# Will this change to a Trainium2 kernel pass its check?

The kernel runs 3 model parts in a row (aimv2, helium, llama1b) on the 8 cores of one Trainium2 chip. It is written with Tile and Bass and kept as a source tree under src/, which a build step joins into one file. The check builds it, runs it in the instruction-level simulator with the race detector on, and compares the outputs with a reference. The source before the change passes.

## The change

~~~diff
--- a/src/aimv2/stages.py
+++ b/src/aimv2/stages.py
@@ -83,7 +83,6 @@
         L.ends(A, pe="a_wg a_wu a_hmT1 a_rp00 a_rp01 a_sq0 ones consts", act="a_sil1 a_y0 a_sq0 a_rs0 eps",
                dve="a_y0 a_rs0 a_x1")
     spread(K, 0)
-    spread(K, 1)
 def last_loads(K):
     K.X.settle("mix")
     with K.section("last_loads") as (nc, A, L, W, R):
--- a/src/common/exchange.py
+++ b/src/common/exchange.py
@@ -14,11 +14,11 @@
     def slot(self):
         self.used += 1
         return self.handle.sems[self.used - 1]
-    def move(self, out, src, group="last", **pattern):
+    def move(self, out, src, group="last", alone=False, **pattern):
         arrived = self.slot()
         read, sources = self.groups.get(group) or self.groups.setdefault(group, (self.slot(), []))
         inc = self.handle.remote_dma_broadcast_einops(out, src, remote_sem=arrived, local_sem=read, **pattern)
-        self.handle.wait_inc(arrived, inc, acquire=[out])
+        self.handle.wait_inc(arrived, inc, acquire=[out], block_collective=alone)
         sources.append(src)
     def settle(self, group):
         read, sources = self.groups.pop(group)
--- a/src/helium/stages.py
+++ b/src/helium/stages.py
@@ -34,7 +34,7 @@
 def scout(K):
     with K.section("helium_scout") as (nc, A, L, W, R):
         projection.scout(nc, A, L, R)
-    K.X.move(K.A["h_x3A"][:, :, :, :], K.A["h_x3"][:, :, :], repeat="R p n t -> S p R n t")
+    K.X.move(K.A["h_x3A"][:, :, :, :], K.A["h_x3"][:, :, :], alone=True, repeat="R p n t -> S p R n t")
 def output(K, i):
     with K.section(f"helium_output{i}") as (nc, A, L, W, R):
         projection.block(nc, A, L, R, i)
--- a/src/schedule.py
+++ b/src/schedule.py
@@ -27,6 +27,7 @@
         aimv2.rows(K, 0)
         helium.turn_weights(K, 0)
         helium.mix(K, 0)
+        aimv2.spread(K, 1)
         aimv2.close(K)
         aimv2.rows(K, 1)
         llama.pairs(K, "K")
~~~

## Review

The diff moves aimv2 spread(K, 1) from src/aimv2/stages.py to a new line in src/schedule.py, ahead of aimv2.close, and adds block_collective to a move in src/common/exchange.py. This read of src/schedule.py is to show in which order the stages around the new line are issued.

~~~text
$ cat -n src/schedule.py | sed -n '1,70p'
1	from src.aimv2 import config as a_config
2	from src.aimv2 import stages as aimv2
3	from src.common import consts, kit
4	from src.helium import config as h_config
5	from src.helium import stages as helium
6	from src.llama1b import config as l_config
7	from src.llama1b import stages as llama
8	def run(tc, ins, outs):
9	    K = kit.Kit(tc, ins, (consts.TENSORS, a_config.TENSORS, h_config.TENSORS, l_config.TENSORS),
10	                a_config.RECEIVED + h_config.RECEIVED + l_config.RECEIVED)
11	    with K.exchanges():
12	        aimv2.attention(K)
13	        llama.constants(K)
14	        aimv2.output(K)
15	        aimv2.first_up(K)
16	        aimv2.down(K, 0, 0)
17	        aimv2.down(K, 0, 1)
18	        aimv2.second_up(K)
19	        aimv2.last_loads(K)
20	        aimv2.down(K, 1, 0)
21	        aimv2.down(K, 1, 1)
22	        K.warm(12)
23	        helium.project(K, 0)
24	        helium.turn(K, 0)
25	        helium.scores(K, 0)
26	        helium.divide(K, 0)
27	        aimv2.rows(K, 0)
28	        helium.turn_weights(K, 0)
29	        helium.mix(K, 0)
30	        aimv2.close(K)
31	        aimv2.rows(K, 1)
32	        llama.pairs(K, "K")
33	        helium.scout(K)
34	        helium.send(K, 0)
35	        aimv2.result(K, 0)
36	        aimv2.result(K, 1)
37	        helium.project(K, 1)
38	        helium.turn(K, 1)
39	        llama.keys(K, range(0, 4))
40	        helium.scores(K, 1)
41	        llama.keys(K, range(4, 8))
42	        helium.divide(K, 1)
43	        llama.merge(K)
44	        llama.gain(K)
45	        K.warm(10)
46	        llama.project(K)
47	        helium.turn_weights(K, 1)
48	        helium.project(K, 2)
49	        helium.mix(K, 1)
50	        helium.send(K, 1)
51	        llama.place(K)
52	        helium.turn(K, 2)
53	        llama.pairs(K, "V")
54	        llama.scores(K)
55	        llama.exponents(K)
56	        helium.scores(K, 2)
57	        llama.divide(K)
58	        helium.output(K, 0)
59	        llama.turn_weights(K)
60	        helium.divide(K, 2)
61	        helium.turn_weights(K, 2)
62	        helium.mix(K, 2)
63	        helium.send(K, 2)
64	        llama.mix(K)
65	        helium.output(K, 1)
66	        store(K, outs[0][:, :].rearrange("(i p) n -> p i n", p=128), K.A["a_y0A"][:, :, :])
67	        store_block(K, outs, 0)
68	        llama.output(K)
69	        helium.output(K, 2)
70	        store_block(K, outs, 1)
~~~

src/schedule.py shows helium project 0 to mix 0 at lines 23 to 29, then aimv2.close at line 30 and aimv2.rows(K, 1) at line 31. From the first hunk of the diff, what do spread, rows and the section whose end the hunk shows in src/aimv2/stages.py do, and which tiles end there?

~~~text
$ cat -n src/aimv2/stages.py | sed -n '40,119p'
40	        pe.warm(nc, A, L, 2)
41	        n = projection.factor(nc, A, L, R, A["a_sq"], A["a_rs"][:, :], s, 1024, config.EPS)
42	        for h in range(2):
43	            projection.spread(nc, A, L, h, n)
44	        nc.scalar.preload_act_table_set("silu_and_others")
45	        L.ends(A, pe="a_wo a_mixS a_sq ones consts", act="a_xrT a_x1 a_sq a_rs eps", dve="a_xrT a_x1 a_xg a_g a_rs")
46	    for h in range(2):
47	        K.X.move(K.A[f"a_hmT{h}"][:, :, :, :], K.A[f"a_hm{h}"][:, :, :], repeat="R p k t -> S p R k t")
48	    with K.section("helium_fold_q") as (nc, A, L, W, R):
49	        fold.gains(nc, A, L, W)
50	        fold.chunks(nc, A, L, W, "q", range(8))
51	        L.ends(A, dve="h_g2 h_g")
52	        angles.turn(nc, A, L, R)
53	        pe.warm(nc, A, L, 28)
54	def send(K, h, p):
55	    K.X.move(K.A[f"a_rp{h}{p}"][:, :, :, :], K.A[f"a_yp{h}{p}"][:, :, :, :].rearrange("p s k t -> p (s k t)"), f"parts{h}",
56	             rearrange="R p (S k t) -> S p R k t", sizes=dict(R=8, S=8, k=4, t=32))
57	def down(K, h, p):
58	    with K.section(f"aimv2_down{h}{p}") as (nc, A, L, W, R):
59	        hidden.down(nc, A, L, R, h, p, 0)
60	        if h == 0:
61	            fold.chunks(nc, A, L, W, "v", (2 * p, 2 * p + 1))
62	        L.ends(A, pe=f"a_wd a_hid{h}")
63	    send(K, h, p)
64	def first_up(K):
65	    with K.section("aimv2_up0") as (nc, A, L, W, R):
66	        for n, (h, m) in enumerate(((0, 0), (0, 1), (0, 2), (1, 0))):
67	            hidden.up(nc, A, L, R, h, m)
68	            fold.chunks(nc, A, L, W, "k", (2 * n, 2 * n + 1))
69	        L.ends(A, pe="a_wg a_wu a_hmT0 a_hmT1", act="a_sil0 a_sil1", dve="a_sil1 a_hid1")
70	def spread(K, i):
71	    K.X.move(K.A[f"a_uT{i}"][:, :, :, :], K.A[f"a_u{i}"][:, :, :], repeat="R p k t -> S p R k t")
72	def second_up(K):
73	    with K.section("aimv2_up1") as (nc, A, L, W, R):
74	        for m in (1, 2):
75	            hidden.up(nc, A, L, R, 1, m)
76	            fold.chunks(nc, A, L, W, "v", (2 * m + 2, 2 * m + 3))
77	        nc.scalar.preload_act_table_set(norms.TABLES)
78	        pe.warm(nc, A, L, 6)
79	        for p in range(2):
80	            s = closing.reduce(nc, A, L, R, 0, p)
81	        pe.warm(nc, A, L, 2)
82	        closing.norm(nc, A, L, R, 0, s)
83	        L.ends(A, pe="a_wg a_wu a_hmT1 a_rp00 a_rp01 a_sq0 ones consts", act="a_sil1 a_y0 a_sq0 a_rs0 eps",
84	               dve="a_y0 a_rs0 a_x1")
85	    spread(K, 0)
86	    spread(K, 1)
87	def last_loads(K):
88	    K.X.settle("mix")
89	    with K.section("last_loads") as (nc, A, L, W, R):
90	        for which in ("k", "v"):
91	            l_loads.side(nc, A, W, K.ins, which)
92	        l_loads.weights(nc, A, W, K.ins)
93	def close(K):
94	    with K.section("aimv2_close") as (nc, A, L, W, R):
95	        for p in range(2):
96	            s = closing.reduce(nc, A, L, R, 1, p)
97	        closing.norm(nc, A, L, R, 1, s)
98	        L.ends(A, pe="a_rp10 a_rp11 a_sq1 ones consts", act="a_y1 a_sq1 a_rs1 eps", dve="a_y1 a_rs1 a_x1")
99	    spread(K, 2)
100	def rows(K, h):
101	    K.X.settle(f"parts{h}")
102	    with K.section(f"aimv2_rows{h}") as (nc, A, L, W, R):
103	        closing.rows(nc, A, L, R, h)
104	        L.ends(A, pe=f"a_y{h} consts")
105	    blocks = 2 - h
106	    K.X.move(K.A[f"h_x2{h}"][:, :, :], K.A[f"a_rows{h}"][0:16 * blocks, :, :].rearrange("t c n -> t (c n)"),
107	             rearrange="R (i t) (S n) -> S (R t) i n", sizes=dict(i=blocks, t=16, S=8))
108	def result(K, h):
109	    y0, rows, blocks = K.A["a_y0A"], K.A[f"a_rows{h}"], config.BLOCKS[2 * h:2 * h + 2]
110	    def pairs(r):
111	        return [(y0[16 * r:16 * r + 16, block, :], rows[16 * j:16 * j + 16, 0, :]) for j, block in enumerate(blocks)]
112	    K.X.to_first([y0[:, block, :] for block in blocks], pairs)
~~~

src/aimv2/stages.py shows spread(K, i) broadcasting a_u{i} into a_uT{i}, called for i = 0 and 1 at lines 85 and 86, behind closing.norm(..., 0, s) at line 82, and for i = 2 at line 99, behind closing.norm(..., 1, s) at line 97, and rows(K, h) running closing.rows. Which lines over the whole of src/ write, read, place or end the a_u and a_uT tiles?

~~~text
$ grep -rnE 'a_uT|a_u[0-9{]|a_u\b' src
src/aimv2/stages.py:71:    K.X.move(K.A[f"a_uT{i}"][:, :, :, :], K.A[f"a_u{i}"][:, :, :], repeat="R p k t -> S p R k t")
src/aimv2/config.py:28:    TENSORS += [(f"a_u{_i}", (128, 8, 16), BF), (f"a_uT{_i}", (128, 8, 8, 16), BF)]
src/aimv2/config.py:30:RECEIVED = ("a_mixS", "a_hmT0", "a_hmT1", "a_rp00", "a_rp01", "a_rp10", "a_rp11", "a_uT0", "a_uT1", "a_uT2",
src/aimv2/close.py:22:        L.dve.up(nc.vector.tensor_tensor(out=A[f"a_u{2 * h + j}"][:, :, :], in0=A[f"a_y{h}"][:, :, t],
src/aimv2/close.py:24:        L.dve.last(A[f"a_u{2 * h + j}"])
src/helium/stages.py:8:        L.ends(A, pe=f"a_uT{i} h_fq h_fk h_fv", act="h_qb", dve="h_qb")
src/helium/qkv.py:4:    u, tok = A[f"a_uT{i}"], slice(i * 128, (i + 1) * 128)
~~~

The diff changes move in src/common/exchange.py, and stages such as rows call settle from that class. What do slot, move, settle and the rest of the file set as order between sends, waits and the release of sources?

~~~text
$ cat -n src/common/exchange.py | sed -n '1,70p'
1	from contextlib import contextmanager
2	from concourse.mybir import EngineType as E
3	from concourse.replica_groups import get_cc_xor_peer_info
4	GROUPS = [list(range(8))]
5	NODE = 128
6	def peer(core, distance):
7	    return get_cc_xor_peer_info(core, distance)
8	def engines(rank):
9	    return bin(peer(rank, rank).peer_dma_mask).count("1")
10	class Exchange:
11	    def __init__(self, tc, handle):
12	        self.tc, self.handle, self.used = tc, handle, 0
13	        self.groups, self.arms = {}, (self.slot(), [])
14	    def slot(self):
15	        self.used += 1
16	        return self.handle.sems[self.used - 1]
17	    def move(self, out, src, group="last", **pattern):
18	        arrived = self.slot()
19	        read, sources = self.groups.get(group) or self.groups.setdefault(group, (self.slot(), []))
20	        inc = self.handle.remote_dma_broadcast_einops(out, src, remote_sem=arrived, local_sem=read, **pattern)
21	        self.handle.wait_inc(arrived, inc, acquire=[out])
22	        sources.append(src)
23	    def settle(self, group):
24	        read, sources = self.groups.pop(group)
25	        self.handle.wait_inc(read, self.tc.nc.gpsimd.remote_dma_broadcast_local_sem_inc * len(sources),
26	                             acquire_for_writing=sources, block_collective=True)
27	    def to_first(self, out, pairs):
28	        arrived, (read, sent) = self.slot(), self.arms
29	        total = sum(engines(r) * len(pairs(r)) for r in range(8))
30	        for arm in self.tc.SwitchCoreId([E.Pool], n=NODE):
31	            rank = arm.logical % 8
32	            to = peer(arm.logical, rank)
33	            for dst, src in pairs(rank):
34	                self.handle.remote_dma(dst, src, remote_sem=arrived, local_sem=read, pid=to.peer_pid,
35	                                       routing_id=to.peer_routing_id, dma_engine_mask=to.peer_dma_mask)
36	            if rank == 0:
37	                self.handle.wait_inc(arrived, total, acquire=out)
38	        sent.append(pairs)
39	    def close(self):
40	        self.settle("last")
41	        read, sent = self.arms
42	        for arm in self.tc.SwitchCoreId([E.Pool], n=NODE):
43	            rank = arm.logical % 8
44	            sources = [src for pairs in sent for _, src in pairs(rank)]
45	            self.handle.wait_inc(read, engines(rank) * len(sources), acquire_for_writing=sources, block_collective=True)
46	@contextmanager
47	def opened(tc, outs, count):
48	    with tc.collective(replica_groups=GROUPS, shared_outs=outs, sems=count) as handle:
49	        exchange = Exchange(tc, handle)
50	        yield exchange
51	        exchange.close()
~~~

exchange.py shows that each move takes a slot of its own for arrival, that the group shares one read slot, and that settle already passes block_collective=True. The grep put the writer of a_u{2*h+j} at close.py line 22, its L.dve.last at line 24, and the reader of a_uT at qkv.py line 4. What does lib/concourse do with block_collective, in which files and lines?

~~~text
$ grep -rnE 'block_collective|acquire_for_writing|def wait_inc' lib/concourse
(library or docs, not printed)
~~~

The grep listed a_u and a_uT at lines 28 and 30 of src/aimv2/config.py, with a_uT1 in RECEIVED. Which tiles stand around them?

~~~text
$ cat -n src/aimv2/config.py | sed -n '1,50p'
1	from src.common.dtypes import BF, F32
2	EPS = 1e-5
3	NEXT_EPS = 1e-6
4	SCALE = 0.088388348
5	BLOCKS = (1, 2, 3, 0)
6	F_CHUNKS = ((0, 128), (128, 128), (256, 96))
7	TENSORS = [
8	    ("a_x", (128, 4, 1024), BF), ("a_xr", (64, 1024), BF), ("a_g2", (128, 2, 8), BF), ("a_g", (128, 2, 8), F32),
9	    ("a_wq", (128, 8, 128), BF), ("a_wk", (128, 8, 128), BF), ("a_wv", (128, 8, 128), BF),
10	    ("a_wo", (128, 8, 1024), BF), ("a_wg", (128, 8, 352), BF), ("a_wu", (128, 8, 352), BF), ("a_wd", (128, 3, 1024), BF),
11	    ("a_ss", (128, 8), F32), ("a_junk", (128, 1024), BF), ("a_hs", (128, 4, 1024), BF), ("a_hT", (128, 8, 512), BF),
12	    ("a_qT", (128, 512), BF), ("a_kT", (128, 512), BF), ("a_v", (128, 4, 128), BF),
13	    ("a_stat", (128, 4, 3), F32), ("a_p", (128, 4, 512), BF), ("a_pT", (128, 4, 512), BF),
14	    ("a_mixT", (128, 512), BF), ("a_mixS", (128, 8, 64), BF),
15	    ("a_xrT", (128, 8, 64), BF), ("a_x1", (128, 8, 64), F32), ("a_sq", (128, 8, 64), BF), ("a_xg", (128, 8, 64), F32),
16	    ("a_rs", (128, 64), F32),
17	]
18	for _h in range(2):
19	    TENSORS += [
20	        (f"a_hm{_h}", (128, 8, 32), BF), (f"a_hmT{_h}", (128, 8, 8, 32), BF),
21	        (f"a_sil{_h}", (128, 3, 256), BF), (f"a_hid{_h}", (128, 3, 256), BF),
22	        (f"a_y{_h}", (128, 8, 32), BF), (f"a_sq{_h}", (128, 8, 32), BF), (f"a_rs{_h}", (128, 32), F32),
23	        (f"a_rows{_h}", (32, 2, 1024), BF),
24	    ]
25	    for _p in range(2):
26	        TENSORS += [(f"a_yp{_h}{_p}", (128, 8, 4, 32), BF), (f"a_rp{_h}{_p}", (128, 8, 4, 32), BF)]
27	for _i in range(3):
28	    TENSORS += [(f"a_u{_i}", (128, 8, 16), BF), (f"a_uT{_i}", (128, 8, 8, 16), BF)]
29	TENSORS += [("a_y0A", (128, 4, 1024), BF)]
30	RECEIVED = ("a_mixS", "a_hmT0", "a_hmT1", "a_rp00", "a_rp01", "a_rp10", "a_rp11", "a_uT0", "a_uT1", "a_uT2",
31	            "a_y0A")
~~~

The grep put the write of a_u{2*h+j} at line 22 of src/aimv2/close.py and its L.dve.last at line 24. What do reduce, norm and rows there read and write, on which engines, and where do their tiles end?

~~~text
$ cat -n src/aimv2/close.py | sed -n '1,50p'
1	from concourse import mybir
2	from src.aimv2 import config, output
3	from src.common import consts, evac, pe
4	ALU = mybir.AluOpType
5	ACT = mybir.ActivationFunctionType
6	def reduce(nc, A, L, R, h, p):
7	    bank, ks, part = R.take(nc.tensor), slice(4 * p, 4 * p + 4), A[f"a_rp{h}{p}"]
8	    out = A.f32(bank)[:, 0:128].rearrange("p (k t) -> p k t", k=4)
9	    n = L.pe.up(pe.group(nc, out, ((consts.get(A, "ident"), part[:, r, :, :]) for r in range(8))))
10	    L.pe.hold(nc.vector, n)
11	    y = A[f"a_y{h}"][:, ks, :]
12	    n = L.dve.up(nc.vector.tensor_tensor(out=y, in0=out, in1=A["a_x1"][:, ks, 32 * h:32 * h + 32], op=ALU.add))
13	    R.free(bank, L.dve)
14	    L.dve.hold(nc.scalar, n)
15	    return L.act.up(nc.scalar.activation(out=A[f"a_sq{h}"][:, ks, :], in_=y, func=ACT.Square))
16	def norm(nc, A, L, R, h, at):
17	    n = output.factor(nc, A, L, R, A[f"a_sq{h}"], A[f"a_rs{h}"][:, :], at, 1024, config.NEXT_EPS)
18	    L.act.hold(nc.vector, n)
19	    L.dve.hold(nc.vector, L.dve.n)
20	    for j in range(2 - h):
21	        t = slice(16 * j, 16 * j + 16)
22	        L.dve.up(nc.vector.tensor_tensor(out=A[f"a_u{2 * h + j}"][:, :, :], in0=A[f"a_y{h}"][:, :, t],
23	                                         in1=A[f"a_rs{h}"][:, t].unsqueeze(1).to_broadcast((128, 8, 16)), op=ALU.mult))
24	        L.dve.last(A[f"a_u{2 * h + j}"])
25	def rows(nc, A, L, R, h):
26	    n = {}
27	    for c in range(2):
28	        bank = R.take(nc.tensor)
29	        for k in range(8):
30	            last = nc.tensor.matmul(A.f32(bank)[0:32, k::8], A[f"a_y{h}"][:, k, :], consts.get(A, "ident")[:, c * 64:(c + 1) * 64],
31	                                    start=True, stop=True)
32	        n[c] = bank, L.pe.up(last)
33	    for c, (bank, at) in n.items():
34	        evac.leave(nc, A, L, R, "dve" if c else "act", bank, at, A[f"a_rows{h}"][:, 0, c * 512:(c + 1) * 512], A.f32(bank)[0:32, :])
35	    L.act.hold(nc.vector, L.act.n)
36	    L.dve.hold(nc.vector, L.dve.n)
37	    L.dve.up(nc.vector.tensor_copy(out=A[f"a_rows{h}"][:, 1, :], in_=A[f"a_rows{h}"][:, 0, :]))
38	    L.ends(A, act=f"a_rows{h}", dve=f"a_rows{h}")
~~~

In close.py norm writes a_u0 and a_u1 for h=0 at lines 20 to 24 on nc.vector, and a_u2 for h=1. The grep placed wait_inc and its block_collective branch in lib/concourse/tile.py at lines 727 to 806. Does a blocking wait execute on Pool, ahead of later sends?

~~~text
$ cat -n lib/concourse/tile.py | sed -n '727,806p'
(library or docs, not printed)
~~~

Lines 745 to 750 of tile.py say that, for a slot of the collective, block_collective=True turns the marker into a wait that Pool runs ahead of this collective's later sends. The grep listed the a_uT tiles at helium/stages.py line 8, where they end, and at qkv.py line 4. In which stage and order do project(i), send and scout come in src/helium/stages.py?

~~~text
$ cat -n src/helium/stages.py | sed -n '1,60p'
1	from src.helium import attend as attention
2	from src.helium import output as projection
3	from src.helium import qkv, rope
4	def project(K, i):
5	    with K.section(f"helium_qkv{i}") as (nc, A, L, W, R):
6	        for first in (0, 2):
7	            qkv.pair(nc, A, L, R, i, first, "dve" if first else "act")
8	        L.ends(A, pe=f"a_uT{i} h_fq h_fk h_fv", act="h_qb", dve="h_qb")
9	def turn(K, i):
10	    with K.section(f"helium_rope{i}") as (nc, A, L, W, R):
11	        rope.turn(nc, A, L, R, i)
12	        qkv.values(nc, A, L, R, i)
13	        L.ends(A, pe="h_qb consts", act="h_v", dve="h_qb h_t2 h_qr h_csT")
14	def scores(K, i):
15	    with K.section(f"helium_scores{i}") as (nc, A, L, W, R):
16	        attention.exponents(nc, A, L, R, i, attention.scores(nc, A, L, R, i))
17	        L.ends(A, pe="h_qr consts", act=f"h_p{i} h_stat{i}", dve=f"h_stat{i}")
18	def divide(K, i):
19	    with K.section(f"helium_divide{i}") as (nc, A, L, W, R):
20	        attention.divide(nc, A, L, i)
21	        L.ends(A, dve=f"h_p{i} h_stat{i}")
22	def turn_weights(K, i):
23	    with K.section(f"helium_turn{i}") as (nc, A, L, W, R):
24	        attention.turn(nc, A, L, R, i)
25	        L.ends(A, pe=f"h_p{i} consts", act=f"h_pT{i}", dve=f"h_pT{i}" if i == 2 else "")
26	def mix(K, i):
27	    with K.section(f"helium_mix{i}") as (nc, A, L, W, R):
28	        attention.mix(nc, A, L, R, i, i == 0)
29	        L.ends(A, pe=f"h_v h_pT{i}")
30	    if i == 0:
31	        K.X.move(K.A["h_scoutA"][:, :, :, :], K.A["h_scout"][:, :, :], repeat="R p h t -> S p R h t")
32	def send(K, i):
33	    K.X.move(K.A[f"h_mixA{i}"][:, :, :, :], K.A[f"h_mix{i}"][:, :, :], repeat="R p h t -> S p R h t")
34	def scout(K):
35	    with K.section("helium_scout") as (nc, A, L, W, R):
36	        projection.scout(nc, A, L, R)
37	    K.X.move(K.A["h_x3A"][:, :, :, :], K.A["h_x3"][:, :, :], repeat="R p n t -> S p R n t")
38	def output(K, i):
39	    with K.section(f"helium_output{i}") as (nc, A, L, W, R):
40	        projection.block(nc, A, L, R, i)
41	    y1 = K.A[f"h_y1A{i}"]
42	    K.X.to_first([y1[:, :, :]], lambda r: [(y1[:, r, :], K.A[f"h_y1{i}"][:, :])])
~~~

tile.py lines 735 to 774 say that a blocking wait on a slot runs on Pool and holds this collective's later sends, and that the group deadlocks if a held send is part of the awaited set or if a peer depends on one for sending what is counted; helium/stages.py line 37 sends h_x3 before its own wait. Where in src/common/kit.py are tiles placed, and where are last, hold, ends and section set?

~~~text
$ grep -rnE 'def |class |RECEIVED|received|critical|tile\(|alloc|sem|offset|gpsimd|Pool' src/common/kit.py
4:class Kit:
5:    def __init__(self, tc, ins, tables, received):
6:        self.tc, self.nc, self.ins, self.received = tc, tc.nc, ins, received
14:    def exchanges(self):
15:        ordered = {E.PE, E.DVE, E.Pool, E.SP}
16:        self.nc.gpsimd.memset(self.A["l_rp"][:, :], 0.0)
17:        with self.tc.manual_schedule(engines=ordered), exchange.opened(self.tc, [self.A[n][:] for n in self.received], 29) as self.X:
19:    def warm(self, count):
23:    def section(self, name):
~~~

The kit.py grep shows no placement but does show manual_schedule with PE, DVE, Pool and SP ordered at lines 15 to 17, and 29 slots. It did not show last, hold or ends. What do the whole lines of src/common/kit.py show on where tiles come from and how a section is opened and closed?

~~~text
$ cat -n src/common/kit.py | sed -n '1,50p'
1	from contextlib import contextmanager
2	from concourse.mybir import EngineType as E
3	from src.common import arena, consts, exchange, lanes, pe, ring, stream
4	class Kit:
5	    def __init__(self, tc, ins, tables, received):
6	        self.tc, self.nc, self.ins, self.received = tc, tc.nc, ins, received
7	        self.A = arena.Arena(self.nc)
8	        self.A.plan(*tables)
9	        self.table = self.nc.inline_tensor(consts.table(), "consts")
10	        self.L = lanes.Lanes(tc, 12)
11	        self.W, self.R = stream.Stream(self.nc, self.A, self.L), ring.Ring(self.A, range(7))
12	        self.X, self.pid, self.held = None, None, None
13	    @contextmanager
14	    def exchanges(self):
15	        ordered = {E.PE, E.DVE, E.Pool, E.SP}
16	        self.nc.gpsimd.memset(self.A["l_rp"][:, :], 0.0)
17	        with self.tc.manual_schedule(engines=ordered), exchange.opened(self.tc, [self.A[n][:] for n in self.received], 29) as self.X:
18	            yield
19	    def warm(self, count):
20	        with self.section("warm") as (nc, A, L, W, R):
21	            pe.warm(nc, A, L, count)
22	    @contextmanager
23	    def section(self, name):
24	        with self.L.section(name):
25	            self.W.open()
26	            self.R.open()
27	            self.A.ready.clear()
28	            yield self.nc, self.A, self.L, self.W, self.R
~~~

kit.py lines 7 to 11 make an arena, which plans from the tables, and the lanes, neither opened here; manual_schedule keeps Pool in trace order, so spread(K, 1) now follows settle("mix") and settle("parts0"). The grep placed a refusal naming a blocking wait at open_sends.py line 656. On which condition does it refuse?

~~~text
$ cat -n lib/concourse/open_sends.py | sed -n '592,671p'
(library or docs, not printed)
~~~

For a function scheduled without being compiled, open_sends.py lines 649 to 660 return a refusal where a ring reset (REBASE) may find descriptors still in use by a send that counts on its own local_sem, with some path lacking a GpSimd wait for the count. The group "last" is settled only in Exchange.close in the lines read, and the change adds no send. arena.py and lanes.py stayed unread. Does the check agree that the moved send and the blocking arrival wait are ordered?

## Verdict

1. The change moves the a_u1 send from second_up to behind mix(0) and makes Pool wait for h_x3A arrivals before later sends.
2. Source: close.py 20-24 writes a_u1 on nc.vector for h=0, in second_up, still before the send; the grep shows no other named writer. Placement is in the unread arena. Group "last" is settled in close (exchange.py 40), so a later tile over those bytes would likely already have raced.
3. Receiver: a_uT1 is named in qkv.py 4 through project(1), schedule.py 37, behind the new send; acquire=[out] remains at exchange.py 21. Project(0) uses a_uT0, whose send stays.
4. Counts: each move takes its own arrival slot; settle counts the sources of its group (exchange.py 25). Moving one source within "last" changes neither sum nor slot total.
5. Heaviest risk, deadlock: kit.py 15-17 keeps Pool in trace order. tile.py 771-773 names a held send that belongs to the awaited set or that a peer needs first. Each core sends h_x3 before its wait (stages.py 37, exchange.py 20-21). The inputs of scout were not opened; sends behind it start with helium.send(0), likely not needed by scout.
6. Ring reset refusal (open_sends.py 653-659): the same sends were open before, and no send is added, so likely no new reset. Open: arena placement, lane counts and reset positions, weighed as unlikely to fire.

Forecast: passes.

## The check

~~~text
tile_stack_aimv2_helium_llama1b.py: 43 modules, 1366 lines
Relative error of output 0 in the simulator: 3.955e-03
Relative error of output 1 in the simulator: 6.541e-03
Relative error of output 2 in the simulator: 7.869e-03
1 passed
~~~

## What the pass rests on

The check passed, so it saw no unordered access for the moved send and the blocking wait. The reader of a_uT1 was known only from a grep line. What do qkv.py lines around 4 do with a_uT{i}, on which engine, and does anything there guard the read apart from the arrival?

~~~text
$ cat -n src/helium/qkv.py | sed -n '1,35p'
1	from src.common import consts, evac, pe
2	HEADS = (("h_fk", 0), ("h_fq", 0), ("h_fq", 128), ("h_fv", 0))
3	def pair(nc, A, L, R, i, first, on):
4	    u, tok = A[f"a_uT{i}"], slice(i * 128, (i + 1) * 128)
5	    bank = R.take(nc.tensor)
6	    psum = A.f32(bank)[:, 0:256].rearrange("p (c t) -> p c t", c=2)
7	    for c in range(2):
8	        name, at = HEADS[first + c]
9	        last = pe.group(nc, psum[:, c, :].rearrange("p (r t) -> p r t", r=8),
10	                        ((A[name][:, k, at:at + 128], u[:, :, k, :]) for k in range(8)))
11	    evac.leave(nc, A, L, R, on, bank, L.pe.up(last), A["h_qb"][:, first:first + 2, tok], psum)
12	def values(nc, A, L, R, i):
13	    evac.turned(nc, A, L, R, "act", [A["h_qb"][:, 3, i * 128:(i + 1) * 128]], consts.get(A, "ident"), 128, 128, A["h_v"][:, i, :])
~~~

kit.py line 7 makes arena.Arena and line 8 plans the tables, and the placement was left open. How does src/common/arena.py place tiles such as a_u1 and a_uT1, and may bytes be shared by tiles?

~~~text
$ cat -n src/common/arena.py | sed -n '1,60p'
1	from src.common import layout
2	from src.common.dtypes import BF, F32
3	BASE = 16512
4	def width(shape, dtype):
5	    n = 2 if dtype == BF else 4
6	    for s in shape[1:]:
7	        n *= s
8	    return (n + 31) // 32 * 32
9	class Arena:
10	    def __init__(self, nc):
11	        self.nc, self.end, self.t, self.ready = nc, BASE, {}, {}
12	        self.banks = [nc.alloc_psum_tensor(f"bank{i}", (128, 512), F32) for i in range(8)]
13	    def place(self, name, shape, dtype=BF):
14	        t = self.nc.alloc_sbuf_tensor_at(name, tuple(shape), dtype, offset=self.end)
15	        self.end += width(shape, dtype)
16	        self.t[name] = t
17	        return t
18	    def plan(self, *tables):
19	        todo = {name: (shape, dtype) for table in tables for name, shape, dtype in table}
20	        for generations in layout.REGIONS:
21	            start = top = self.end
22	            for names in generations:
23	                self.end = start
24	                for name in names:
25	                    self.place(name, *todo.pop(name))
26	                top = max(top, self.end)
27	            self.end = top
28	        for name, (shape, dtype) in todo.items():
29	            self.place(name, shape, dtype)
30	    def __getitem__(self, name):
31	        return self.t[name]
32	    def f32(self, b):
33	        return self.banks[b][:, :]
34	    def bf16(self, b):
35	        return self.banks[b][:, :].bitcast(BF)
~~~

kit.py line 10 makes lanes.Lanes(tc, 12), and close.py line 24 calls L.dve.last on a_u tiles, left open so far. How does src/common/lanes.py hand a section's last accesses to later instructions such as the send of a_u1?

~~~text
$ cat -n src/common/lanes.py | sed -n '1,80p'
1	from contextlib import contextmanager
2	class Lane:
3	    def __init__(self, home, name):
4	        self.home, self.sem, self.n, self.seen = home, home.tc.alloc_semaphore(name), 0, {}
5	    def up(self, ins, by=1):
6	        ins.then_inc(self.sem, by)
7	        self.n += by
8	        return self.n
9	    def hold(self, engine, n):
10	        if n > self.seen.get(engine.engine, 0):
11	            engine.wait_ge(self.sem, n)
12	            self.seen[engine.engine] = n
13	    def last(self, *tensors):
14	        self.home.done.setdefault((self.sem, self.n), []).extend(t[:] for t in tensors)
15	class Lanes:
16	    def __init__(self, tc, loads):
17	        self.tc, self.done = tc, None
18	        self.pe, self.act, self.dve, self.pool = (Lane(self, n) for n in ("pe", "act", "dve", "pool"))
19	        self.loads = [Lane(self, f"load{i}") for i in range(loads)]
20	    def engine(self, nc, on):
21	        return (nc.vector, self.dve) if on == "dve" else (nc.scalar, self.act)
22	    def ends(self, A, **names):
23	        for lane, text in names.items():
24	            if text:
25	                getattr(self, lane).last(*(A[name] for name in text.split()))
26	    @contextmanager
27	    def section(self, name):
28	        lanes = [self.pe, self.act, self.dve, self.pool, *self.loads]
29	        for lane in lanes:
30	            lane.n, lane.seen = 0, {}
31	        self.done = {}
32	        with self.tc.tile_critical(name=name, done=self.done):
33	            yield
34	            for lane in lanes:
35	                if lane.n:
36	                    self.done.setdefault((lane.sem, lane.n), [])
37	        self.done = None
~~~

qkv.py lines 4 to 10 read a_uT{i} in pe.group; arena.py places unlisted tiles once each, and lanes.py hands done to tile_critical. Which lines in src/helium/output.py read h_scoutA, h_x2 or h_x3A, since scout stands on PE ahead of project(1)?

~~~text
$ grep -rnE 'def |A\[f?"|nc\.|hold' src/helium/output.py
4:def scout(nc, A, L, R):
5:    bank = R.take(nc.tensor)
8:        pairs = [(A["h_wo"][:, j, n::2], A["h_scoutA"][:, j // 2, j % 2, :]) for j in range(16)]
9:        last = pe.group(nc, out[:, n * 16:(n + 1) * 16], [(A["h_x20"][0:32, 0, n::2], consts.get(A, "odd", 32))] + pairs)
10:    evac.leave(nc, A, L, R, "dve", bank, L.pe.up(last), A["h_x3"][:, :, :], out.rearrange("p (n t) -> p n t", n=2))
11:    L.dve.last(A["h_x3"])
12:    L.pe.last(A["h_wo"], A["h_scoutA"], A["h_x20"], A["consts"])
13:def block(nc, A, L, R, i):
14:    bank, x2 = R.take(nc.tensor), A[f"h_x2{i // 2}"]
16:    n = L.pe.up(pe.group(nc, out, ((A[f"h_mixA{i}"][:, j // 2, j % 2, :], A["h_wo"][:, j, :]) for j in range(16))))
17:    L.pe.hold(nc.vector, n)
18:    L.dve.up(nc.vector.tensor_tensor(out=A[f"h_y1{i}"][:, :], in0=out, in1=x2[:, i % 2, :], op=ALU.add))
20:    L.dve.last(A[f"h_y1{i}"], x2)
21:    L.pe.last(A["h_wo"], A[f"h_mixA{i}"])
~~~

output.py lines 8 and 9 show that scout reads h_scoutA and h_x20 and not h_x3A; h_x2{i // 2} and h_mixA{i} are read in block. So scout shows no wait on a_uT1, and qkv.py lines 4 to 10 have none of their own. How does the kernel likely fail when the a_uT1 send and its arrival marker follow project(1) in trace order?

The safety rests on aimv2.spread(K, 1) standing ahead of helium.project(K, 1) in src/schedule.py: Exchange.move line 21 then announces the arrival with acquire=[out], and the pe.group of qkv.py lines 9 and 10, which reads a_uT1, waits for it. Lanes add no wait there. With the move traced behind project(1), PE has no arrival to wait for and reads a_uT1 ahead of the broadcasts. arena.py line 29 likely gives a_uT1 bytes of its own, so the simulator should meet unwritten SBUF.

~~~diff
--- a/src/schedule.py
+++ b/src/schedule.py
@@ -27,7 +27,6 @@
         aimv2.rows(K, 0)
         helium.turn_weights(K, 0)
         helium.mix(K, 0)
-        aimv2.spread(K, 1)
         aimv2.close(K)
         aimv2.rows(K, 1)
         llama.pairs(K, "K")
@@ -36,6 +35,7 @@
         aimv2.result(K, 0)
         aimv2.result(K, 1)
         helium.project(K, 1)
+        aimv2.spread(K, 1)
         helium.turn(K, 1)
         llama.keys(K, range(0, 4))
         helium.scores(K, 1)
~~~

The build should pass, and the simulator should stop at a PE matmul of helium_qkv1, qkv.py lines 9 and 10, on an uninitialized read of a_uT1, likely before the race detector reports anything.

~~~text
tile_stack_aimv2_helium_llama1b.py: 43 modules, 1366 lines
E   concourse.bass_interp.WorkerFailure: Worker process crashed during simulation: 2 (exit code 1), 3 (exit code 1), 4 (exit code 1), 5 (exit code 1), 7 (exit code 1)
E   Worker 2 raised RuntimeError: Attempt to read data for sbuf tensor timed_kernel/a_uT1_188 (id: 100) accessed memory that's uninitialized [len(self.mem_ids) = 145]
E   caused by RuntimeError: in instruction I-2141: OpDebugInfo(OpDebugInfoData { op_name: None, tensorizer_id: None, filename: Some("tile_stack_aimv2_helium_llama1b.py"), lineno: Some(76), bass_funcname: Some("common_pe__group"), kernel_name: Some("test_tile_stack_aimv2_helium_llama1b:timed_kernel"), 
E   (The other workers' errors are in this exception's `raised`, and on stderr.)
1 failed
~~~

## Why

In the changed src/schedule.py, aimv2.spread(K, 1) stands behind the norm of second_up, which writes a_u1, and ahead of helium.project(K, 1). Its move in src/common/exchange.py sends a_u1 and then announces the arrival with acquire=[out], so the matmuls on a_uT1 in src/helium/qkv.py wait for the broadcasts. With that move traced behind project(1), worker 2 raised an uninitialized read of a_uT1 in common_pe__group. That run bears out the order of move and reader, with send and marker shifted together. It does not isolate the blocking wait on h_x3A, which stayed in place; there each core sends h_x3 before it waits, and the changed kernel passed. The kernel held with the a_uT1 move traced ahead of project(1), in second_up or after mix(0), and failed with it traced behind project(1).

Read before the verdict: src/schedule.py:1-70, src/aimv2/stages.py:40-119, src/common/exchange.py:1-70, src/aimv2/config.py:1-50, src/aimv2/close.py:1-50, lib/concourse/tile.py:727-806, src/helium/stages.py:1-60, src/common/kit.py:1-50, lib/concourse/open_sends.py:592-671.
